# Will this change to a Trainium2 kernel pass its check?

The kernel runs 3 model parts in a row (unet, mamba780, pythia1b) on the 8 cores of one Trainium2 chip. It is written with Tile and Bass and kept as a source tree under src/, which a build step joins into one file. The check builds it, runs it in the instruction-level simulator with the race detector on, and compares the outputs with a reference. The source before the change passes.

## The change

~~~diff
--- a/src/common/kit.py
+++ b/src/common/kit.py
@@ -17,7 +17,7 @@
         self.pe, self.act, self.dve, self.pool = (tc.alloc_semaphore(f"{n}_at") for n in ("pe", "act", "dve", "pool"))
         self.par = [tc.alloc_semaphore(f"par{i}") for i in range(5)]
         self.ring = [tc.alloc_semaphore(f"ring{i}") for i in range(RING)]
-        self.sent, self.gone, self.settled = (tc.alloc_semaphore(n) for n in ("sent", "gone", "settled"))
+        self.sent, self.gone, self.rows, self.settled = (tc.alloc_semaphore(n) for n in ("sent", "gone", "rows", "settled"))
         self.recv = [tc.alloc_semaphore(f"recv{i}", fresh=True) for i in range(LANES)]
         self.credit = [tc.alloc_semaphore(f"credit{i}", fresh=True) for i in range(4)]
 def whole(tensor):
--- a/src/mamba/block.py
+++ b/src/mamba/block.py
@@ -14,10 +14,11 @@
     n = ssd.chunk(kit, n, 1, first)
     n = out.run(kit, n, 2, 7)
     n = ssd.values(kit, n, 1)
-    for b in (0, 1, 3):
-        n = handover.block(kit, n, b, (1, 2))
+    n = handover.block(kit, n, 0, (1, 2))
+    n = handover.block(kit, n, 1, (1, 2))
+    n = handover.block(kit, n, 3, (1, 2))
     g.wait_ge(s.act, n.act)
     exchange.grant(kit, 3, [m["Z0"], m["Z1"]])
     exchange.grant(kit, 0, [m["GP"]])
-    return n
+    return out.run(kit, n, 0, 0)
 
--- a/src/pythia/attn.py
+++ b/src/pythia/attn.py
@@ -9,7 +9,7 @@
         pe.wait_ge(s.ring[load % 8], 16 * (load // 8 + 1))
     pe.wait_ge(s.par[4], 16 * PARAM_LOADS)
     for t in range(16):
-        pe.wait_ge(s.dve, ready - 15 + t)
+        pe.wait_ge(s.dve, ready)
         g = slice(32 * (t % 4), 32 * (t % 4) + 32)
         for ps, a, b in halves:
             pe.matmul(ps[g], m["hA"][:, t], m["pqkv"][:, t, a:b], start=t < 4, stop=t >= 12 and t % 4 != 0)
@@ -72,7 +72,7 @@
 def softmax(kit, n):
     nc, m, s = kit.nc, kit.m, kit.s
     v, sx, p = nc.vector, m["sx"], m["pr"][:, 0:129]
-    v.wait_ge(s.dve, n.dve - 1)
+    v.wait_ge(s.dve, n.dve)
     v.tensor_reduce(sx[:, 0:1], m["sall"][:, 0:129], AX.X, ALU.max, negate=True).then_inc(s.dve)
     v.wait_ge(s.dve, n.dve + 1)
     v.tensor_scalar_mul(sx[:, 1:2], sx[:, 0:1], 0.0625).then_inc(s.dve)
--- a/src/pythia/block.py
+++ b/src/pythia/block.py
@@ -1,30 +1,29 @@
 from src.mamba import out, ssd
 from src.pythia import attn, ffn, final, norm
 def project(kit, n):
-    ready, decayed = n.dve + 24, []
+    ready, decayed = n.dve + 12, []
     def decays(kit, n):
         decayed.append(ssd.decays(kit, n, 2))
         return decayed[0]
     n = norm.run(kit, n, decays)
     n = ssd.links(kit, n, 2, decayed[0].act)
     n = attn.project(kit, n, ready)
-    return ffn.up(kit, n, ready + 16), n
+    return ffn.up(kit, n, ready + 4), n
 def attend(kit, n, qkv, values):
     up = n
     n = ssd.quadratic(kit, n, 2, values, qkv.dve)
     inside = n.pe
     n = attn.combine(kit, n, qkv.act, qkv.dve)
     combined = n.dve
+    n = ffn.hidden(kit, n, up.act, up.dve)
+    hid = n.act - 1
     n = ssd.gated(kit, n, 2, inside)
     gated = n.dve
     n = attn.scores(kit, n, combined)
     scored = n.pe
+    n = attn.turn(kit, n, scored)
+    n = attn.softmax(kit, n)
     n = ssd.turned(kit, n, 2, gated)
-    n = attn.turn(kit, n, scored)
-    n = ffn.hidden(kit, n, up.act, up.dve)
-    hid = n.act - 1
-    n = attn.softmax(kit, n)
-    n = out.run(kit, n, 0, 0)
     ffn.down(kit, hid)
     n = attn.weighted(kit, n)
     n = attn.values(kit, n, n.dve)
--- a/src/pythia/ffn.py
+++ b/src/pythia/ffn.py
@@ -7,7 +7,7 @@
     for load in range(UP, UP + 4):
         pe.wait_ge(s.ring[load % 8], 16 * (load // 8 + 1))
     for t in range(16):
-        pe.wait_ge(s.dve, ready - 15 + t)
+        pe.wait_ge(s.dve, ready)
         g = slice(32 * (t % 4), 32 * (t % 4) + 32)
         for i in range(2):
             mm = pe.matmul(kit.ps[(3, 7)[i]][g], m["hM"][:, t], m["pup"][:, t, 512 * i : 512 * i + 512], start=t < 4, stop=t >= 12)
--- a/src/pythia/final.py
+++ b/src/pythia/final.py
@@ -1,4 +1,5 @@
 from src.common import exchange
+from src.common import pe as pe_warm
 from src.common.kit import ALU
 from src.pythia.config import FIRST
 def send(kit, n):
@@ -13,6 +14,7 @@
     ps = kit.ps[5][:, 0:384].rearrange("p (c t) -> p c t", c=16)
     for lo, hi in ((0, 12), (12, 16)):
         pe.matmul(ps[:, lo:hi], m["identb"], m["xs"][:, lo % 12 : lo % 12 + hi - lo, FIRST:], start=lo == 0, stop=False)
+    pe_warm.warm(kit, 4, 10)
     pe.wait_ge(s.recv[0], 128)
     for r in range(8):
         mm = pe.matmul(kit.ps[5][:, 0:384], m["identb"], m["GP"][:, r], start=False, stop=r == 7)
--- a/src/pythia/norm.py
+++ b/src/pythia/norm.py
@@ -47,7 +47,6 @@
             pe.wait_ge(s.pool, n.pool + 1)
         else:
             pe.wait_ge(s.dve, n.dve + 5)
-        pe_warm.warm(kit, 5, 6)
         mm = pe.matmul(rows[:, i], st[:, col : col + 1].to_broadcast([32, 128]), m["identf"][R, R], start=True, stop=True)
     mm.then_inc(s.pe)
     v.wait_ge(s.act, n.act + 1)
@@ -56,10 +55,13 @@
     v.wait_ge(s.dve, n.dve + 7)
     v.tensor_tensor(m["xh"], m["xh"], rows[:, 1:2].to_broadcast([128, 12, 32]), ALU.mult).then_inc(s.dve)
     v.wait_ge(s.dve, n.dve + 8)
-    for name, gain, shift in (("hA", GA, BA), ("hM", GM, BM)):
-        for t in range(16):
-            g, b = (m["pp"][:, i + t : i + t + 1] for i in (gain, shift))
-            v.tensor_scalar(m[name][:, t], m["xh"][:, t % 12], g, b, ALU.mult, ALU.add).then_inc(s.dve)
-    pe_warm.warm(kit, 5, 8)
-    return then._replace(pe=then.pe + 1, dve=n.dve + 40, pool=n.pool + 1)
+    for k, (name, gain, shift) in enumerate((("hA", GA, BA), ("hM", GM, BM))):
+        for lo, hi in ((0, 12), (12, 16)):
+            x, width = m["xh"][:, lo % 12 : lo % 12 + hi - lo], hi - lo
+            g, b = (m["pp"][:, i + lo : i + hi].unsqueeze(2).to_broadcast([128, width, 32]) for i in (gain, shift))
+            v.tensor_tensor(m["xgain"][:, lo:hi], x, g, ALU.mult).then_inc(s.dve)
+            v.wait_ge(s.dve, n.dve + 9 + 4 * k + lo // 6)
+            v.tensor_tensor(m[name][:, lo:hi], m["xgain"][:, lo:hi], b, ALU.add).then_inc(s.dve)
+    pe_warm.warm(kit, 5, 4)
+    return then._replace(pe=then.pe + 1, dve=n.dve + 16, pool=n.pool + 1)
 
--- a/src/pythia/plan.py
+++ b/src/pythia/plan.py
@@ -20,6 +20,7 @@
     ("xs", 192704, (128, 12, 32), BF16, P_LN, P_END),
     ("hA", 68800, (128, 16, 32), BF16, P_LN, P_QKV),
     ("hM", 69824, (128, 16, 32), BF16, P_LN, P_FF),
+    ("xgain", 40960, (128, 16, 32), F32, P_LN, P_LN),
     ("lst", 211968, (128, 32), F32, P_LN, P_LN),
     ("qkvp", 199616, (128, 3, 256), BF16, P_QKV, P_QKV),
     ("rt", 59392, (128, 4, 2, 32), F32, P_QKV, P_QKV),
--- a/src/schedule.py
+++ b/src/schedule.py
@@ -37,8 +37,10 @@
     return cache.turn(kit, n, range(6), (2, 6))
 def settle(kit, n):
     g, s = kit.nc.gpsimd, kit.s
-    for lane, count in ((6, 64), (5, 64), (7, 16), (0, 128)):
+    for lane, count in ((5, 64), (6, 64), (7, 16)):
         g.wait_ge(s.recv[lane], count)
+        g.sem_inc(s.rows, 1)
+    g.wait_ge(s.recv[0], 128)
     g.wait_ge(s.sent, n.sent)
     g.wait_ge(s.gone, 16 * GRANTS)
     for i in range(8):
@@ -60,7 +62,7 @@
             stream.hold(kit, s.pe, n.pe - proj.PE_END + group)
             at = pythia_weights.rest(kit, name, at)
         n = block.scan(kit, n)
-        values = n.pool - 4
+        values = n.pool - 5
         rows = n
         n, qkv = pythia_block.project(kit, n)
         stream.hold(kit, s.pe, qkv.pe)
@@ -71,9 +73,11 @@
         done[s.pool, rows.pool] = [m["y0n"]]
         done[s.act, n.act] = done[s.dve, n.dve] = [m["orow"]]
         done[s.pool, n.pool] = []
-        done[s.settled, 1] = [ap for name, ap in m.items() if name not in ("y0n", "orow")] + kit.ps
+        for i, b in enumerate((2, 0, 1)):
+            done[s.rows, i + 1] = [m[f"Z{b}"]]
+        done[s.settled, 1] = [ap for name, ap in m.items() if name not in ("y0n", "orow", "Z0", "Z1", "Z2")] + kit.ps
     handover.store(kit)
-    for b in range(3):
+    for b in (2, 0, 1):
         out.store(kit, b)
     kit.nc.sync.dma_start(out=kit.outs[2], in_=m["orow"])
 
--- a/src/unet/attn.py
+++ b/src/unet/attn.py
@@ -2,85 +2,86 @@
 from src.common import exchange
 from src.common.kit import ACT, ALU, AX, N
 from src.unet.config import BK, BQ, BV, WK, WQ, WV
-PE_AT, ACT_AT, DVE_AT = (8, 12, 17, 22, 26), (8, 11, 15, 19, 21), (6, 12, 18, 24, 28)
 PE_END, ACT_END, DVE_END = 31, 24, 32
-S_AT = (4, 7, 11, 15, 20)
-O_AT = (12, 17, 22, 26, 30)
-M_AT = (15 + 1, 20 + 1, 25, 29, 31)
-MOUT_AT = (15, 19, 21, 23, 24)
-P_AT = (3, 4, 7, 8, 10, 11, 13, 14, 17, 18)
-MAX_AT = (2, 3, 4, 5, 8, 9, 14, 15, 20, 21)
-def scores(kit, n, b):
-    nc, m, s = kit.nc, kit.m, kit.s
-    for h in range(2):
-        rows = slice(64 * h, 64 * h + 64)
-        mm = nc.tensor.matmul(kit.ps[(2 + h, 6 + h)[b % 2]], m["q"][rows, 128 * b : 128 * b + 128], m["km"][rows, b // 4], start=True, stop=True)
-    mm.then_inc(s.pe)
+S_AT, T_AT = (4, 6, 8, 10, 13), (11, 15, 19, 23, 27)
+O_AT, M_AT = (14, 18, 22, 26, 30), (17, 21, 25, 29, 31)
+P_AT = (3, 4, 6, 7, 9, 10, 11, 12, 14, 15)
+TOUT_ACT, MOUT_AT = (13, 16, 18, 20, 22), (17, 19, 21, 23, 24)
+MAX_AT = (2, 3, 4, 5, 6, 7, 9, 10, 12, 13)
+TOUT_DVE, OOUT_AT = (11, 17, 21, 25, 29), (16, 20, 24, 28, 32)
+def banks(b):
+    return (6, 7) if b % 2 else (2, 3)
 def project_pe(kit, n):
     nc, m, s = kit.nc, kit.m, kit.s
     pe = nc.tensor
     def weights(first):
         for load in range(first, first + 3):
             pe.wait_ge(s.ring[load % 8], 16 * (load // 8 + 1))
-    def tiles(bank, w, lo, rhs, width):
+    def tiles(bank, w, lo, rhs, width, first=False):
         for t in range(10):
-            if bank == 0:
+            if first:
                 pe.wait_ge(s.dve, n.dve - 9 + t)
             mm = pe.matmul(kit.ps[bank][:, 0:width], m[w][:, t, lo : lo + 128], rhs(t), start=t == 0, stop=t == 9)
         mm.then_inc(s.pe)
-    def values(b):
-        for t in range(10):
-            ps = kit.ps[6 + b // 2][:, 256 * (b % 2) : 256 * (b % 2) + 256]
-            mm = pe.matmul(ps, m["hp"][:, t, 2 + 128 * b : 130 + 128 * b], m["wv"][:, t], start=t == 0, stop=t == 9)
-        return mm
+    def values(i):
+        for b in (2 * i, 2 * i + 1):
+            for t in range(10):
+                ps = kit.ps[4 + i][:, 256 * (b % 2) : 256 * (b % 2) + 256]
+                mm = pe.matmul(ps, m["hp"][:, t, 2 + 128 * b : 130 + 128 * b], m["wv"][:, t], start=t == 0, stop=t == 9)
+        mm.then_inc(s.pe)
     h = lambda t: m["hp"][:, t, 2:514]
     weights(WK)
     pe.wait_ge(s.act, n.act)
-    tiles(0, "wk", 0, h, 512)
+    tiles(0, "wk", 0, h, 512, True)
     weights(WQ)
     tiles(1, "wq", 0, h, 512)
     weights(WV)
     weights(WV + 3)
     values(0)
-    values(1).then_inc(s.pe)
     pe.wait_ge(s.act, n.act + 1)
     pe.wait_ge(s.dve, n.dve + 1)
     scores(kit, n, 0)
-    values(2)
-    values(3).then_inc(s.pe)
+    values(1)
+    scores(kit, n, 1)
     weights(WK + 3)
-    tiles(4, "wk", 128, h, 512)
-    pe.wait_ge(s.act, n.act + 5)
-    scores(kit, n, 1)
+    tiles(0, "wk", 128, h, 512)
+    pe.wait_ge(s.act, n.act + P_AT[1])
+    scores(kit, n, 2)
     weights(WQ + 3)
     pe.wait_ge(s.pool, n.pool + 2)
-    tiles(5, "wq", 128, lambda t: m["hx"][:, t], 128)
+    tiles(1, "wq", 128, lambda t: m["hx"][:, t], 128)
+    pe.wait_ge(s.act, n.act + P_AT[3])
+    scores(kit, n, 3)
+def scores(kit, n, b):
+    nc, m, s = kit.nc, kit.m, kit.s
+    for h in range(2):
+        rows = slice(64 * h, 64 * h + 64)
+        mm = nc.tensor.matmul(kit.ps[banks(b)[h]], m["q"][rows, 128 * b : 128 * b + 128], m["km"][rows, b // 4], start=True, stop=True)
+    mm.then_inc(s.pe)
 def attend_pe(kit, n):
     nc, m, s = kit.nc, kit.m, kit.s
     pe = nc.tensor
     def turn_mix(b):
-        pe.wait_ge(s.dve, n.dve + DVE_AT[b] + (6 if b < 3 else 4))
+        pe.wait_ge(s.dve, n.dve + OOUT_AT[b])
         pe.transpose(kit.psb(4 + b % 2)[:, 512:640], m["mixn"][:, b], m["identb"]).then_inc(s.pe)
     for b in range(5):
         for h in range(2):
             pe.wait_ge(s.act, n.act + P_AT[2 * b + h])
-            if b:
-                pe.wait_ge(*((s.dve, n.dve + DVE_AT[b - 1] + 1) if h else (s.act, n.act + ACT_AT[b - 1] + 1)))
+            if h:
+                pe.wait_ge(s.dve, n.dve + (TOUT_DVE[b - 1] if b else 8))
+            else:
+                pe.wait_ge(s.act, n.act + (TOUT_ACT[b - 1] if b else 8))
             for r in range(4):
                 part = slice(128 * r, 128 * r + 128)
-                mm = pe.transpose(kit.psb(h)[:, part], m["p"][:, (2 * b + h) % 4, part], m["identb"])
+                mm = pe.transpose(kit.psb(h)[:, part], m["p"][:, 2 * b + h, part], m["identb"])
             mm.then_inc(s.pe)
-        if b < 3:
-            pe.wait_ge(s.act, n.act + P_AT[2 * b + 1])
-            if b == 2:
-                pe.wait_ge(s.dve, n.dve + 6)
-            scores(kit, n, b + 2)
-        if b:
+        if b == 0:
+            pe.wait_ge(s.act, n.act + P_AT[5])
+            scores(kit, n, 4)
+        else:
             turn_mix(b - 1)
-        if b == 1:
-            pe.wait_ge(s.dve, n.dve + 6)
         for h in range(2):
-            pe.wait_ge(*((s.dve, n.dve + DVE_AT[b] + 1) if h else (s.act, n.act + ACT_AT[b] + 1)))
+            pe.wait_ge(*((s.dve, n.dve + TOUT_DVE[b]) if h else (s.act, n.act + TOUT_ACT[b])))
             lo = 128 * (b // 4) + 64 * h
             for r in range(4):
                 lhs = m["pT"][:, (2 * b + h) % 4, 128 * r : 128 * r + 128]
@@ -92,16 +93,15 @@
     a = nc.scalar
     def key(i, group):
         a.wait_ge(s.pe, n.pe + group)
-        a.activation(m["km"][:, i], kit.ps[4 * i], ACT.Identity, bias=m["po"][:, BK, i : i + 1]).then_inc(s.act)
+        a.activation(m["km"][:, i], kit.ps[0], ACT.Identity, bias=m["po"][:, BK, i : i + 1]).then_inc(s.act)
     def value(i, group):
         a.wait_ge(s.pe, n.pe + group)
-        a.copy(m["va"][:, 2 * i : 2 * i + 2].rearrange("p b c -> p (b c)"), kit.ps[6 + i]).then_inc(s.act)
+        a.copy(m["va"][:, 2 * i : 2 * i + 2].rearrange("p b c -> p (b c)"), kit.ps[4 + i]).then_inc(s.act)
     def exps(b):
-        for h in range(2):
-            u = 2 * b + h
+        sm = m["smax"]
+        for u in (2 * b, 2 * b + 1):
             a.wait_ge(s.dve, n.dve + MAX_AT[u])
-            sm = m["smax"]
-            a.activation(m["p"][:, u % 4], kit.ps[(2 + h, 6 + h)[b % 2]], ACT.Exp, bias=sm[:, u : u + 1], accum_out=sm[:, 10 + u : 11 + u]).then_inc(s.act)
+            a.activation(m["p"][:, u], kit.ps[banks(b)[u % 2]], ACT.Exp, bias=sm[:, u : u + 1], accum_out=sm[:, 10 + u : 11 + u]).then_inc(s.act)
     def mixed(b):
         a.wait_ge(s.pe, n.pe + M_AT[b])
         a.activation(m["hs"][:, 128 * b : 128 * b + 128], kit.psb(4 + b % 2)[:, 512:640], ACT.Identity, bias=m["po"][:, BV, b // 4 : b // 4 + 1]).then_inc(s.act)
@@ -109,15 +109,17 @@
     value(0, 3)
     exps(0)
     value(1, 5)
-    key(1, 6)
     exps(1)
+    key(1, 7)
+    exps(2)
+    exps(3)
     a.wait_ge(s.sent, n.sent)
     for b in range(5):
-        a.wait_ge(s.pe, n.pe + PE_AT[b] + 1)
+        a.wait_ge(s.pe, n.pe + T_AT[b])
         a.copy(m["pT"][:, 2 * b % 4], kit.psb(0)[:, 0:512]).then_inc(s.act)
-        if b < 3:
-            exps(b + 2)
-        if b:
+        if b == 0:
+            exps(4)
+        else:
             mixed(b - 1)
     mixed(4)
 def run_dve(kit, n):
@@ -126,25 +128,25 @@
     def query(i, group):
         v.wait_ge(s.pe, n.pe + group)
         width = (512, 128)[i]
-        v.tensor_scalar(m["q"][:, 512 * i : 512 * i + width], kit.ps[(1, 5)[i]][:, 0:width], m["po"][:, BQ, i : i + 1], 0.125, ALU.add, ALU.mult).then_inc(s.dve)
+        v.tensor_scalar(m["q"][:, 512 * i : 512 * i + width], kit.ps[1][:, 0:width], m["po"][:, BQ, i : i + 1], 0.125, ALU.add, ALU.mult).then_inc(s.dve)
     def maxima(b):
         v.wait_ge(s.pe, n.pe + S_AT[b])
         for h in range(2):
             u = 2 * b + h
-            v.tensor_reduce(sm[:, u : u + 1], kit.ps[(2 + h, 6 + h)[b % 2]], AX.X, ALU.max, negate=True).then_inc(s.dve)
+            v.tensor_reduce(sm[:, u : u + 1], kit.ps[banks(b)[h]], AX.X, ALU.max, negate=True).then_inc(s.dve)
     query(0, 2)
-    maxima(0)
-    maxima(1)
-    query(1, 8)
+    for b in range(3):
+        maxima(b)
+    query(1, 9)
+    maxima(3)
     for b in range(5):
-        at = n.dve + DVE_AT[b] + (3 if b < 3 else 1)
-        v.wait_ge(s.pe, n.pe + PE_AT[b] + 2)
+        v.wait_ge(s.pe, n.pe + T_AT[b] + 1)
         v.tensor_copy(m["pT"][:, (2 * b + 1) % 4], kit.psb(1)[:, 0:512]).then_inc(s.dve)
-        if b < 3:
-            maxima(b + 2)
+        if b == 0:
+            maxima(4)
         v.wait_ge(s.pe, n.pe + O_AT[b])
         v.reciprocal(sm[:, 20 + 2 * b : 22 + 2 * b], sm[:, 10 + 2 * b : 12 + 2 * b]).then_inc(s.dve)
-        v.wait_ge(s.dve, at + 1)
+        v.wait_ge(s.dve, n.dve + OOUT_AT[b] - 2)
         for h in range(2):
             cols = slice(64 * h, 64 * h + 64)
             v.tensor_scalar_mul(m["mixn"][:, b, cols], kit.ps[4 + b % 2][:, cols], sm[:, 20 + 2 * b + h : 21 + 2 * b + h]).then_inc(s.dve)
@@ -155,7 +157,7 @@
     exchange.grant(kit, 1, [m["Gm"]])
     for lo in (0, 5):
         g.tensor_copy(m["hx"][:, lo : lo + 5], m["hp"][:, lo : lo + 5, bass.ds(block * 128 + 2, 128)]).then_inc(s.pool)
-    g.wait_ge(s.pe, n.pe + 8)
+    g.wait_ge(s.pe, n.pe + 9)
     exchange.grant(kit, 2, [m["G0"]])
     g.wait_ge(s.credit[1], 16)
     for lane, (b, lo, hi) in enumerate(((1, 0, 256), (3, 256, 512), (4, 512, 640)), 2):
--- a/src/unet/plan.py
+++ b/src/unet/plan.py
@@ -4,7 +4,7 @@
 ROWS = [
     ("c1", 0, (128, 30, 160), BF16, U_IN, U_C1),
     ("c2", 9600, (128, 30, 160), BF16, U_IN, U_C2),
-    ("G", 19200, (128, 10, 512), BF16, U_IN, U_QKV),
+    ("G", 19200, (128, 10, 512), BF16, U_IN, U_C2),
     ("wq", 30720, (128, 10, 256), BF16, U_IN, U_QKV),
     ("wk", 35840, (128, 10, 256), BF16, U_IN, U_QKV),
     ("wv", 40960, (128, 10, 256), BF16, U_IN, U_QKV),
@@ -34,7 +34,7 @@
     ("q", 0, (128, 640), BF16, U_QKV, U_AT),
     ("km", 1280, (128, 2, 512), BF16, U_QKV, U_AT),
     ("va", 3328, (128, 4, 256), BF16, U_QKV, U_AT),
-    ("p", 5376, (128, 4, 512), BF16, U_AT, U_AT),
+    ("p", 15360, (128, 10, 512), BF16, U_AT, U_AT),
     ("pT", 9472, (128, 4, 512), BF16, U_AT, U_AT),
     ("mixn", 13568, (128, 5, 128), BF16, U_AT, U_O),
     ("smax", 14848, (128, 40), F32, U_AT, U_AT),
~~~

## Review

The change adds xgain, adds semaphore rows and reorders the PE, ACT and DVE queues. In which order do the stages run, and how do settle and the done table release memory?

~~~text
$ cat -n src/schedule.py | sed -n '1,78p'
1	from src.common import consts, exchange, pe, stream
2	from src.common.kit import N
3	from src.mamba import block, handover, out, prenorm, proj
4	from src.mamba import plan as mamba_plan
5	from src.mamba import weights as mamba_weights
6	from src.pythia import block as pythia_block
7	from src.pythia import cache, norm
8	from src.pythia import plan as pythia_plan
9	from src.pythia import weights as pythia_weights
10	from src.pythia.config import END, OUT, V
11	from src.unet import attn, conv, intake, output, weights
12	from src.unet import plan as unet_plan
13	GRANTS = 8
14	ROWS = [*consts.ROWS, *unet_plan.ROWS, *mamba_plan.ROWS, *pythia_plan.ROWS]
15	def early_loads(kit):
16	    recv = kit.s.recv
17	    weights.convs(kit)
18	    stream.hold(kit, recv[2], 64)
19	    weights.projections(kit, "kq")
20	    stream.hold(kit, recv[2], 112)
21	    weights.projections(kit, "v")
22	    at = mamba_weights.run(kit)
23	    stream.hold(kit, recv[4], 16)
24	    pythia_weights.cache(kit, "pK", at)
25	    stream.hold(kit, recv[5], 48)
26	    pythia_weights.cache(kit, "pV", V)
27	    pythia_weights.first(kit)
28	def unet(kit, n):
29	    n = consts.build(kit, n)
30	    early_loads(kit)
31	    n = intake.run(kit, n)
32	    n = conv.first(kit, n, mamba_weights.params)
33	    n = conv.second(kit, n, pythia_weights.parameters)
34	    n = attn.run(kit, n)
35	    pe.warm(kit, 2, 16)
36	    n = output.run(kit, n)
37	    return cache.turn(kit, n, range(6), (2, 6))
38	def settle(kit, n):
39	    g, s = kit.nc.gpsimd, kit.s
40	    for lane, count in ((6, 64), (5, 64), (7, 16), (0, 128)):
41	        g.wait_ge(s.recv[lane], count)
42	    g.wait_ge(s.sent, n.sent)
43	    g.wait_ge(s.gone, 16 * GRANTS)
44	    for i in range(8):
45	        g.wait_ge(s.ring[i], 16 * ((END - 1 - i) // 8 + 1))
46	    g.sem_inc(s.settled, 1)
47	def run(kit):
48	    s, m, done = kit.s, kit.m, {}
49	    with kit.tc.tile_critical(name="all", done=done):
50	        n = unet(kit, N())
51	        turned = n.pe
52	        n = norm.setup(kit, n, 4)
53	        n = prenorm.setup(kit, n)
54	        pe.warm(kit, 1, 20)
55	        n = block.project(kit, n)
56	        stream.hold(kit, s.pe, turned)
57	        at = pythia_weights.rest(kit, "pwo", OUT)
58	        at = pythia_weights.rest(kit, "pdB", at)
59	        for name, group in (("pdA", 8), ("pdC", 17)):
60	            stream.hold(kit, s.pe, n.pe - proj.PE_END + group)
61	            at = pythia_weights.rest(kit, name, at)
62	        n = block.scan(kit, n)
63	        values = n.pool - 4
64	        rows = n
65	        n, qkv = pythia_block.project(kit, n)
66	        stream.hold(kit, s.pe, qkv.pe)
67	        pythia_weights.rest(kit, "pdD", at)
68	        n = pythia_block.attend(kit, n, qkv, values)
69	        settle(kit, n)
70	        done[s.act, rows.act] = [m["y0n"]]
71	        done[s.pool, rows.pool] = [m["y0n"]]
72	        done[s.act, n.act] = done[s.dve, n.dve] = [m["orow"]]
73	        done[s.pool, n.pool] = []
74	        done[s.settled, 1] = [ap for name, ap in m.items() if name not in ("y0n", "orow")] + kit.ps
75	    handover.store(kit)
76	    for b in range(3):
77	        out.store(kit, b)
78	    kit.nc.sync.dma_start(out=kit.outs[2], in_=m["orow"])
~~~

src/schedule.py shows settle waiting on recv and ring before line 46, and done releasing tiles by semaphore counts. One hazard is xgain at byte 40960 in stage P_LN. Mamba tiles may lie at the same bytes. Which rows of src/mamba/plan.py lie at bytes 40960 to 43008, and until which stage?

~~~text
$ cat -n src/mamba/plan.py | sed -n '1,62p'
1	from src.common.arena import BF16, F32, M_OUT, M_PRE, M_PROJ, M_SSD, P_AT, P_END, U_IN, U_O
2	D = 168064
3	S = 5120
4	V = 69824
5	C = 209312
6	ROWS = [
7	    ("mz", 51200, (128, 12, 392), BF16, U_IN, M_PROJ),
8	    ("mu", 60608, (128, 12, 384), BF16, U_IN, M_PROJ),
9	    ("mpg", V, (128, 12, 256), BF16, U_IN, M_PROJ),
10	    ("mwo", 76928, (128, 24, 192), BF16, U_IN, M_OUT),
11	    ("G0", 30720, (128, 10, 512), BF16, U_O, M_SSD),
12	    ("y0n", D, (128, 4, 1536), BF16, M_SSD, P_END),
13	    ("xg", D + 12288, (128, 12, 384), BF16, M_PRE, M_PROJ),
14	    ("up", D + 21504, (128, 5, 388), BF16, M_PROJ, M_PROJ),
15	    ("uS", D + 25408, (128, 5, 384), BF16, M_PROJ, P_AT),
16	    ("sz", D + 29248, (128, 3, 384), BF16, M_PROJ, P_AT),
17	    ("rbc", D + 31552, (128, 384), F32, M_PRE, M_PROJ),
18	    ("t1", D + 33088, (128, 384), F32, M_SSD, P_AT),
19	    ("yb", D + 34624, (128, 384), BF16, M_SSD, P_AT),
20	    ("sqb", 40960, (128, 10, 384), BF16, M_PRE, M_PRE),
21	    ("dup", D, (128, 384), BF16, M_PRE, M_PRE),
22	    ("dg", 0, (128, 20, 128), BF16, M_PRE, M_PROJ),
23	    ("gob", 50912, (128, 3), BF16, U_IN, P_AT),
24	    ("mrows", 50560, (128, 128), BF16, U_IN, M_PRE),
25	    ("pm", S, (128, 36), F32, M_PRE, P_AT),
26	    ("rst", S + 160, (128, 3), F32, M_PRE, M_PROJ),
27	    ("mrs", S + 192, (128, 3, 2), F32, M_OUT, P_AT),
28	    ("dtb", 50816, (128, 6), BF16, U_IN, M_PROJ),
29	    ("alog", 50848, (128, 6), BF16, U_IN, M_PROJ),
30	    ("skp", 50880, (128, 6), BF16, U_IN, P_AT),
31	    ("aneg", S + 320, (128, 6), F32, M_PRE, M_PROJ),
32	    ("wts", S + 352, (128, 10), BF16, M_PRE, M_PRE),
33	    ("dx", S + 384, (128, 3, 6), F32, M_PROJ, M_PROJ),
34	    ("dl", S + 480, (128, 3, 6), F32, M_PROJ, M_PROJ),
35	    ("dt", S + 576, (128, 3, 6), F32, M_PROJ, P_AT),
36	    ("dA", S + 672, (128, 3, 6), F32, M_PROJ, M_SSD),
37	    ("lr", S + 768, (128, 3, 6), F32, M_PROJ, M_SSD),
38	    ("nlr", S + 864, (128, 3, 6), F32, M_PROJ, P_AT),
39	    ("elr", S + 960, (128, 3, 6), F32, M_PROJ, P_AT),
40	    ("dte", S + 1056, (128, 3, 6), F32, M_PROJ, M_SSD),
41	    ("ec", S + 1152, (128, 3, 6), F32, M_PROJ, P_AT),
42	    ("dAb", C, (128, 2, 18), BF16, M_PROJ, P_AT),
43	    ("trib", C + 96, (128, 128), BF16, U_IN, P_AT),
44	    ("vT", S + 1312, (128, 3, 384), BF16, M_PROJ, P_AT),
45	    ("vdt", S + 3616, (128, 3, 384), BF16, M_PROJ, P_AT),
46	    ("vs", S + 5920, (128, 3, 384), BF16, M_PROJ, P_AT),
47	    ("fd", S + 8224, (128, 6, 128), BF16, M_PROJ, P_AT),
48	    ("lk", 47136, (128, 2, 6, 128), BF16, M_PROJ, P_AT),
49	    ("vde", V, (128, 2, 384), BF16, M_SSD, M_SSD),
50	    ("pn", V + 1536, (128, 2, 128), BF16, M_SSD, M_SSD),
51	    ("gT", V + 2048, (128, 3, 128), BF16, M_SSD, P_AT),
52	    ("H", V + 2816, (128, 2, 384), BF16, M_SSD, P_AT),
53	    ("ys", V + 4352, (128, 3, 400), BF16, M_SSD, P_AT),
54	    ("Y2", 40960, (128, 8, 386), BF16, M_PROJ, M_OUT),
55	    ("Y0", D + 12288, (128, 8, 386), BF16, M_SSD, P_AT),
56	    ("Y1", D + 18464, (128, 8, 386), BF16, M_SSD, P_AT),
57	    ("xres", C + 352, (128, 3, 192), BF16, M_SSD, P_AT),
58	    ("yo", C + 1504, (128, 3, 192), BF16, M_SSD, P_AT),
59	    ("Z2", 27648, (128, 8, 192), BF16, M_OUT, P_END),
60	    ("Z0", 30720, (128, 8, 192), BF16, M_OUT, P_END),
61	    ("Z1", 0, (128, 8, 192), BF16, M_OUT, P_END),
62	]
~~~

The plan shows xgain would take the 2048 bytes from 40960, where Y2 and sqb lie. out.run now runs for block 0 at the end of scan, ahead of the norm stage. What does src/mamba/out.py wait for and count?

~~~text
$ cat -n src/mamba/out.py | sed -n '1,35p'
1	from src.common import exchange
2	from src.common.kit import ALU, AX
3	from src.common.arena import F32
4	from src.mamba.config import COLS, EPS, WO
5	from src.mamba.ssd import LANE
6	GATHERED = {2: 32, 0: 32, 1: 144}
7	ZLANE = {2: 5, 0: 6, 1: 7}
8	def run(kit, n, b, bank):
9	    nc, m, s = kit.nc, kit.m, kit.s
10	    v, pe, g = nc.vector, nc.tensor, nc.gpsimd
11	    Y, r, ps = m[f"Y{b}"], m["mrs"][:, b], kit.ps[bank][:, 0:COLS]
12	    v.wait_ge(s.recv[LANE[b]], GATHERED[b])
13	    sums = Y[:, :, 384:386].bitcast(F32).rearrange("p r one -> p (r one)")
14	    v.tensor_reduce(r[:, 0:1], sums, AX.X, ALU.add).then_inc(s.dve)
15	    v.wait_ge(s.dve, n.dve + 1)
16	    v.tensor_scalar(r[:, 0:1], r[:, 0:1], 1.0 / 3072.0, EPS, ALU.mult, ALU.add).then_inc(s.dve)
17	    g.wait_ge(s.dve, n.dve + 2)
18	    g.tensor_tensor(r[:, 1:2], r[:, 0:1], m["mhalf"], ALU.pow).then_inc(s.pool)
19	    pe.wait_ge(s.recv[LANE[b]], GATHERED[b])
20	    pe.wait_ge(s.ring[WO % 8], 16 * (WO // 8 + 1))
21	    pe.wait_ge(s.dve, n.dve)
22	    pe.wait_ge(s.act, n.act)
23	    for k in range(24):
24	        lhs = Y[:, k // 3, 128 * (k % 3) : 128 * (k % 3) + 128]
25	        mm = pe.matmul(ps, lhs, m["mwo"][:, k], start=k == 0, stop=k == 23)
26	    mm.then_inc(s.pe)
27	    v.wait_ge(s.pool, n.pool + 1)
28	    v.wait_ge(s.pe, n.pe + 1)
29	    v.scalar_tensor_tensor(m["yo"][:, b], ps, r[:, 1:2], m["xres"][:, b], ALU.mult, ALU.add).then_inc(s.dve)
30	    g.wait_ge(*((s.credit[2], 32) if b == 2 else (s.credit[3], 16)))
31	    g.wait_ge(s.dve, n.dve + 3)
32	    exchange.send(kit, ZLANE[b], m[f"Z{b}"], m["yo"][:, b])
33	    return n._replace(pe=n.pe + 1, dve=n.dve + 3, pool=n.pool + 1, sent=n.sent + 16)
34	def store(kit, b):
35	    kit.nc.sync.dma_start(out=kit.outs[1][128 * b : 128 * b + 128], in_=kit.m[f"Z{b}"].rearrange("p r c -> p (r c)"))
~~~

The grants of Z0, Z1 and GP stand before the moved out.run in the changed scan. Which calls does src/mamba/block.py make before them?

~~~text
$ cat -n src/mamba/block.py | sed -n '1,22p'
1	from src.common import exchange
2	from src.mamba import handover, out, prenorm, proj, ssd
3	def project(kit, n):
4	    xg_at = n.dve + 2
5	    n = prenorm.run(kit, n)
6	    return proj.run(kit, n, xg_at)
7	def scan(kit, n):
8	    m, s, g = kit.m, kit.s, kit.nc.gpsimd
9	    n = ssd.states(kit, n)
10	    n = ssd.chunk(kit, n, 0, n.pool)
11	    n = ssd.values(kit, n, 0)
12	    first = n.pool
13	    n = handover.block(kit, n, 2, (1, 2))
14	    n = ssd.chunk(kit, n, 1, first)
15	    n = out.run(kit, n, 2, 7)
16	    n = ssd.values(kit, n, 1)
17	    for b in (0, 1, 3):
18	        n = handover.block(kit, n, b, (1, 2))
19	    g.wait_ge(s.act, n.act)
20	    exchange.grant(kit, 3, [m["Z0"], m["Z1"]])
21	    exchange.grant(kit, 0, [m["GP"]])
22	    return n
~~~

attend in src/pythia/block.py is reordered by the change, and project there gets new counts. What is the old order in full, up to the last lines?

~~~text
$ cat -n src/pythia/block.py | sed -n '1,34p'
1	from src.mamba import out, ssd
2	from src.pythia import attn, ffn, final, norm
3	def project(kit, n):
4	    ready, decayed = n.dve + 24, []
5	    def decays(kit, n):
6	        decayed.append(ssd.decays(kit, n, 2))
7	        return decayed[0]
8	    n = norm.run(kit, n, decays)
9	    n = ssd.links(kit, n, 2, decayed[0].act)
10	    n = attn.project(kit, n, ready)
11	    return ffn.up(kit, n, ready + 16), n
12	def attend(kit, n, qkv, values):
13	    up = n
14	    n = ssd.quadratic(kit, n, 2, values, qkv.dve)
15	    inside = n.pe
16	    n = attn.combine(kit, n, qkv.act, qkv.dve)
17	    combined = n.dve
18	    n = ssd.gated(kit, n, 2, inside)
19	    gated = n.dve
20	    n = attn.scores(kit, n, combined)
21	    scored = n.pe
22	    n = ssd.turned(kit, n, 2, gated)
23	    n = attn.turn(kit, n, scored)
24	    n = ffn.hidden(kit, n, up.act, up.dve)
25	    hid = n.act - 1
26	    n = attn.softmax(kit, n)
27	    n = out.run(kit, n, 0, 0)
28	    ffn.down(kit, hid)
29	    n = attn.weighted(kit, n)
30	    n = attn.values(kit, n, n.dve)
31	    n = ffn.attended(kit, n, n.dve)
32	    n = final.send(kit, n)
33	    n = out.run(kit, n, 1, 0)
34	    return final.finish(kit, n)
~~~

The reordered softmax, turn and hidden use counts carried in n. What does each function of src/pythia/attn.py wait for and return at lines 1 to 75?

~~~text
$ cat -n src/pythia/attn.py | sed -n '1,75p'
1	from src.common.kit import ACT, ALU, AX
2	from src.pythia.config import FIRST, QKV, V
3	from src.pythia.weights import PARAM_LOADS
4	def project(kit, n, ready):
5	    nc, m, s = kit.nc, kit.m, kit.s
6	    v, pe = nc.vector, nc.tensor
7	    halves = ((kit.ps[5], 0, 512), (kit.ps[6][:, 0:256], 512, 768))
8	    for load in range(QKV, QKV + 3):
9	        pe.wait_ge(s.ring[load % 8], 16 * (load // 8 + 1))
10	    pe.wait_ge(s.par[4], 16 * PARAM_LOADS)
11	    for t in range(16):
12	        pe.wait_ge(s.dve, ready - 15 + t)
13	        g = slice(32 * (t % 4), 32 * (t % 4) + 32)
14	        for ps, a, b in halves:
15	            pe.matmul(ps[g], m["hA"][:, t], m["pqkv"][:, t, a:b], start=t < 4, stop=t >= 12 and t % 4 != 0)
16	    for ps, a, b in halves:
17	        mm = pe.matmul(ps[0:32], m["ones"][0:1, 0:32], m["brow"][:, a:b], start=False, stop=True)
18	    mm.then_inc(s.pe)
19	    qk = kit.ps[5].rearrange("p (i e) -> p i e", i=2)
20	    lo, hi = qk[:, :, 0:32], qk[:, :, 32:64]
21	    cos, sin = (m["cs"][:, i : i + 1].to_broadcast([128, 2, 32]) for i in range(2))
22	    v.wait_ge(s.pe, n.pe + 1)
23	    for i, (a, b) in enumerate(((lo, cos), (hi, sin), (hi, cos), (lo, sin))):
24	        v.tensor_tensor(m["rt"][:, i], a, b, ALU.mult).then_inc(s.dve)
25	    v.tensor_copy(m["qkvp"][:, 0:2, 64:256], qk[:, :, 64:256]).then_inc(s.dve)
26	    v.wait_ge(s.dve, n.dve + 4)
27	    v.tensor_tensor(m["qkvp"][:, 0:2, 0:32], m["rt"][:, 0], m["rt"][:, 1], ALU.subtract).then_inc(s.dve)
28	    v.tensor_tensor(m["qkvp"][:, 0:2, 32:64], m["rt"][:, 2], m["rt"][:, 3], ALU.add).then_inc(s.dve)
29	    nc.scalar.wait_ge(s.pe, n.pe + 1)
30	    nc.scalar.copy(m["qkvp"][:, 2], kit.ps[6][:, 0:256]).then_inc(s.act)
31	    return n._replace(pe=n.pe + 1, act=n.act + 1, dve=n.dve + 7)
32	def combine(kit, n, act, dve):
33	    nc, m, s = kit.nc, kit.m, kit.s
34	    v = nc.vector
35	    flat, ps = m["qkvp"].rearrange("p k e -> p (k e)"), kit.ps[4][:, 0:192]
36	    nc.tensor.wait_ge(s.act, act)
37	    nc.tensor.wait_ge(s.dve, dve)
38	    for i in range(6):
39	        mm = nc.tensor.matmul(ps[:, 32 * i : 32 * i + 32], flat[:, 128 * i : 128 * i + 128], m["sel4b"], start=True, stop=True)
40	    mm.then_inc(s.pe)
41	    v.wait_ge(s.pe, n.pe + 1)
42	    v.tensor_copy(m["qT"], ps[:, 0:64].rearrange("p (e t) -> p e t", e=2)).then_inc(s.dve)
43	    v.tensor_copy(m["qkvT"].rearrange("p k t -> p (k t)"), ps).then_inc(s.dve)
44	    v.memset(m["s32"], 0.0).then_inc(s.dve)
45	    v.wait_ge(s.dve, n.dve + 2)
46	    v.tensor_tensor(m["prod"], m["qkvT"][:, 0:2], m["qkvT"][:, 2:4], ALU.mult).then_inc(s.dve)
47	    return n._replace(pe=n.pe + 1, dve=n.dve + 4)
48	def scores(kit, n, dve):
49	    nc, m, s = kit.nc, kit.m, kit.s
50	    pe, out = nc.tensor, kit.ps[5][:, 0:32]
51	    pe.wait_ge(s.dve, dve - 3)
52	    for b in range(24):
53	        t = FIRST + b
54	        for e in range(2):
55	            pe.matmul(out[:, t : t + 1], m["KT"][:, b, e], m["qT"][:, e, t : t + 1], start=e == 0, stop=e == 1)
56	    pe.wait_ge(s.dve, dve)
57	    for e in range(2):
58	        mm = pe.matmul(kit.ps[6][0:32, 256:257], m["prod"][:, e], m["onesf"][:, 0:1], start=e == 0, stop=e == 1)
59	    mm.then_inc(s.pe)
60	    return n._replace(pe=n.pe + 1)
61	def turn(kit, n, scored):
62	    nc, m, s = kit.nc, kit.m, kit.s
63	    v = nc.vector
64	    v.wait_ge(s.pe, scored)
65	    v.tensor_copy(m["s32"][:, FIRST:], kit.ps[5][:, FIRST:32]).then_inc(s.dve)
66	    nc.tensor.wait_ge(s.dve, n.dve + 1)
67	    nc.tensor.transpose(kit.ps[6][0:32, 0:128], m["s32"], m["identf"]).then_inc(s.pe)
68	    v.wait_ge(s.pe, n.pe + 1)
69	    v.tensor_copy(m["sall"][:, 0:128], kit.ps[6][0:32, 0:128]).then_inc(s.dve)
70	    v.tensor_copy(m["sall"][:, 128:129], kit.ps[6][0:32, 256:257]).then_inc(s.dve)
71	    return n._replace(pe=n.pe + 1, dve=n.dve + 3)
72	def softmax(kit, n):
73	    nc, m, s = kit.nc, kit.m, kit.s
74	    v, sx, p = nc.vector, m["sx"], m["pr"][:, 0:129]
75	    v.wait_ge(s.dve, n.dve - 1)
~~~

hidden moves ahead of gated, scores and turn, and out.run(0, 0) into scan. Which banks, counts and lanes does src/mamba/ssd.py use?

~~~text
$ cat -n src/mamba/ssd.py | sed -n '1,80p'
1	from src.common import exchange
2	from src.common.arena import F32
3	from src.common.kit import ACT, ALU
4	from src.mamba import proj
5	from src.mamba.config import ORDER
6	LANE = {2: 3, 0: 4, 1: 2}
7	INSIDE, BEFORE, DECAY, TURNED = (0, 5, 0), (3, None, 2), (None, (1, 2), (1, 2)), (4, 4, 3)
8	def wide(col):
9	    return col.unsqueeze(2).to_broadcast([128, 6, 64])
10	def heads(ap):
11	    return ap.rearrange("p (h e) -> p h e", h=6)
12	def states(kit, n):
13	    nc, m, s = kit.nc, kit.m, kit.s
14	    v = nc.vector
15	    nc.tensor.wait_ge(s.act, n.act)
16	    nc.tensor.wait_ge(s.dve, n.dve)
17	    for b in range(2):
18	        mm = nc.tensor.matmul(kit.ps[6 + b][:, 0:384], m["pn"][:, b], m["vde"][:, b], start=True, stop=True)
19	    mm.then_inc(s.pe)
20	    v.wait_ge(s.pe, n.pe + 1)
21	    v.tensor_tensor(heads(m["t1"]), heads(kit.ps[6][:, 0:384]), wide(m["ec"][:, 1]), ALU.mult).then_inc(s.dve)
22	    v.wait_ge(s.dve, n.dve + 1)
23	    v.tensor_tensor(m["H"][:, 1], m["t1"], kit.ps[7][:, 0:384], ALU.add).then_inc(s.dve)
24	    nc.scalar.wait_ge(s.dve, n.dve + 1)
25	    nc.scalar.copy(m["H"][:, 0], kit.ps[6][:, 0:384]).then_inc(s.act)
26	    return n._replace(pe=n.pe + 1, act=n.act + 1, dve=n.dve + 2)
27	def values(kit, n, b):
28	    g, m, s = kit.nc.gpsimd, kit.m, kit.s
29	    g.tensor_tensor(heads(m["vdt"][:, b]), heads(m["vT"][:, b]), wide(m["dt"][:, b]), ALU.mult).then_inc(s.pool)
30	    proj.skip(kit, b, slice(0, 384), 0, 6)
31	    return n._replace(pool=n.pool + 2)
32	def decays(kit, n, i):
33	    s, b = kit.s, ORDER[i]
34	    kit.nc.tensor.wait_ge(s.act, n.act)
35	    kit.nc.tensor.wait_ge(s.dve, n.dve)
36	    proj.decays(kit, DECAY[i], b)
37	    kit.nc.scalar.wait_ge(s.dve, n.dve)
38	    proj.fades(kit, n, b, (1, 2), DECAY[i])
39	    return n._replace(pe=n.pe + 2, act=n.act + 6)
40	def links(kit, n, i, act):
41	    proj.links(kit, ORDER[i], i % 2, act - 6)
42	    return n._replace(dve=n.dve + 6)
43	def quadratic(kit, n, i, values_at, links_at):
44	    nc, m, s = kit.nc, kit.m, kit.s
45	    pe, b = nc.tensor, ORDER[i]
46	    inside = kit.ps[INSIDE[i]][:, 0:384]
47	    pe.wait_ge(s.pool, values_at)
48	    pe.wait_ge(s.dve, links_at)
49	    pe.matmul(inside, m["identb"], m["vs"][:, b], start=True, stop=False)
50	    for h in range(6):
51	        part = slice(64 * h, 64 * h + 64)
52	        mm = pe.matmul(inside[:, part], m["lk"][:, i % 2, h], m["vdt"][:, b, part], start=False, stop=h == 5)
53	    mm.then_inc(s.pe)
54	    if b:
55	        pe.matmul(kit.ps[BEFORE[i]][:, 0:384], m["uS"][:, 4, 128 * b : 128 * b + 128], m["H"][:, b - 1], start=True, stop=True).then_inc(s.pe)
56	    return n._replace(pe=n.pe + (2 if b else 1))
57	def gated(kit, n, i, group):
58	    v, m, s = kit.nc.vector, kit.m, kit.s
59	    b = ORDER[i]
60	    inside = kit.ps[INSIDE[i]][:, 0:384]
61	    v.wait_ge(s.pe, group)
62	    if b:
63	        v.tensor_tensor(heads(m["t1"]), heads(kit.ps[BEFORE[i]][:, 0:384]), wide(m["elr"][:, b]), ALU.mult).then_inc(s.dve)
64	        v.wait_ge(s.dve, n.dve + 1)
65	        v.tensor_tensor(m["t1"], m["t1"], inside, ALU.add).then_inc(s.dve)
66	        v.wait_ge(s.dve, n.dve + 2)
67	        v.tensor_tensor(m["yb"], m["t1"], m["sz"][:, b], ALU.mult).then_inc(s.dve)
68	    else:
69	        v.tensor_tensor(m["yb"], inside, m["sz"][:, b], ALU.mult).then_inc(s.dve)
70	    return n._replace(dve=n.dve + (3 if b else 1))
71	def turned(kit, n, i, gated_at):
72	    nc, m, s = kit.nc, kit.m, kit.s
73	    pe, v, g, b = nc.tensor, nc.vector, nc.gpsimd, ORDER[i]
74	    ys = m["ys"][:, i]
75	    nc.scalar.wait_ge(s.dve, gated_at)
76	    nc.scalar.activation(m["t1"], m["yb"], ACT.Square, accum_out=ys[:, 384:386].bitcast(F32)).then_inc(s.act)
77	    pe.wait_ge(s.dve, gated_at)
78	    ps = kit.psb(TURNED[i])
79	    for k in range(3):
80	        mm = pe.transpose(ps[:, 128 * k : 128 * k + 128], m["yb"][:, k::3], m["identb"])
~~~

hidden is moved up in attend, and down now comes right after turned. Which banks, tiles and counts does src/pythia/ffn.py use?

~~~text
$ cat -n src/pythia/ffn.py | sed -n '1,68p'
1	from src.common.kit import ACT, ALU
2	from src.pythia.config import BU, DOWN, FIRST, OUT, UP
3	BANKS = (1, 2, 3, 7)
4	def up(kit, n, ready):
5	    nc, m, s = kit.nc, kit.m, kit.s
6	    pe = nc.tensor
7	    for load in range(UP, UP + 4):
8	        pe.wait_ge(s.ring[load % 8], 16 * (load // 8 + 1))
9	    for t in range(16):
10	        pe.wait_ge(s.dve, ready - 15 + t)
11	        g = slice(32 * (t % 4), 32 * (t % 4) + 32)
12	        for i in range(2):
13	            mm = pe.matmul(kit.ps[(3, 7)[i]][g], m["hM"][:, t], m["pup"][:, t, 512 * i : 512 * i + 512], start=t < 4, stop=t >= 12)
14	    mm.then_inc(s.pe)
15	    nc.vector.wait_ge(s.pe, n.pe + 1)
16	    nc.vector.tensor_copy(m["upS"][:, 0:512], kit.ps[3]).then_inc(s.dve)
17	    nc.scalar.wait_ge(s.pe, n.pe + 1)
18	    nc.scalar.copy(m["upS"][:, 512:1024], kit.ps[7]).then_inc(s.act)
19	    return n._replace(pe=n.pe + 1, act=n.act + 1, dve=n.dve + 1)
20	def hidden(kit, n, act, dve):
21	    nc, m, s = kit.nc, kit.m, kit.s
22	    ps = kit.ps[1][:, 0:256]
23	    nc.tensor.wait_ge(s.act, act)
24	    nc.tensor.wait_ge(s.dve, dve)
25	    for k in range(8):
26	        mm = nc.tensor.matmul(ps[:, 32 * k : 32 * k + 32], m["upS"][:, 128 * k : 128 * k + 128], m["sel4b"], start=True, stop=True)
27	    mm.then_inc(s.pe)
28	    bias = m["pp"][:, BU : BU + 8].unsqueeze(2).to_broadcast([128, 8, 32])
29	    nc.vector.wait_ge(s.pe, n.pe + 1)
30	    nc.vector.tensor_tensor(m["pre"], ps.rearrange("p (k t) -> p k t", k=8), bias, ALU.add).then_inc(s.dve)
31	    nc.scalar.wait_ge(s.dve, n.dve + 1)
32	    nc.scalar.activation(m["hid"], m["pre"], ACT.Gelu_apprx_tanh).then_inc(s.act)
33	    nc.scalar.activation(m["sx"][:, 4:5], m["mhalf"][0:32], ACT.Exp).then_inc(s.act)
34	    return n._replace(pe=n.pe + 1, act=n.act + 2, dve=n.dve + 1)
35	def product(kit, i, lhs, rhs, last):
36	    g = slice(32 * (i % 4), 32 * (i % 4) + 32)
37	    for k, bank in enumerate(BANKS):
38	        mm = kit.nc.tensor.matmul(kit.ps[bank][g], lhs, rhs[:, 512 * k : 512 * k + 512], start=i < 4, stop=last)
39	    return mm
40	def down(kit, act):
41	    pe, m, s = kit.nc.tensor, kit.m, kit.s
42	    for load in range(DOWN, DOWN + 4):
43	        pe.wait_ge(s.ring[load % 8], 16 * (load // 8 + 1))
44	    pe.wait_ge(s.act, act)
45	    rows = [m[name][:, k] for name, count in (("pdA", 2), ("pdB", 1), ("pdC", 2), ("pdD", 3)) for k in range(count)]
46	    for k in range(8):
47	        product(kit, k, m["hid"][:, k], rows[k], k in (6, 7))
48	def attended(kit, n, dve):
49	    nc, m, s = kit.nc, kit.m, kit.s
50	    pe = nc.tensor
51	    pe.wait_ge(s.ring[OUT % 8], 16 * (OUT // 8 + 1))
52	    pe.wait_ge(s.dve, dve)
53	    for e in range(2):
54	        mm = product(kit, 8 + e, m["mixT"][:, e], m["pwo"][:, e], True)
55	    mm.then_inc(s.pe)
56	    for k, bank in enumerate(BANKS):
57	        out = m["dsb"][:, 512 * k : 512 * k + 512]
58	        engine = (nc.vector, nc.scalar)[k % 2]
59	        engine.wait_ge(s.pe, n.pe + 1)
60	        (nc.scalar.copy(out, kit.ps[bank]).then_inc(s.act) if k % 2 else nc.vector.tensor_copy(out, kit.ps[bank]).then_inc(s.dve))
61	    for c in range(16):
62	        if c % 4 == 0:
63	            pe.wait_ge(*((s.act, n.act + c // 8 + 1) if c // 4 % 2 else (s.dve, n.dve + c // 8 + 1)))
64	        mm = pe.matmul(kit.ps[4][:, 32 * c : 32 * c + 32], m["dsb"][:, 128 * c : 128 * c + 128], m["sel4b"], start=True, stop=True)
65	    mm.then_inc(s.pe)
66	    nc.vector.wait_ge(s.pe, n.pe + 2)
67	    nc.vector.tensor_copy(m["part"], kit.ps[4].rearrange("p (c t) -> p c t", c=16)[:, :, FIRST:]).then_inc(s.dve)
68	    return n._replace(pe=n.pe + 2, act=n.act + 2, dve=n.dve + 3)
~~~

The new xgain operations replace 32 DVE operations in src/pythia/norm.py. Which counts, banks and tiles come before them in that file?

~~~text
$ cat -n src/pythia/norm.py | sed -n '1,64p'
1	from src.common import params
2	from src.common import pe as pe_warm
3	from src.common.kit import ALU
4	from src.pythia.config import BA, BD, BM, BO, EPS, GA, GM
5	from src.pythia.weights import PARAM_LOADS
6	R = slice(96, 128)
7	def setup(kit, n, bank):
8	    nc, m, s = kit.nc, kit.m, kit.s
9	    nc.tensor.wait_ge(s.par[4], 16 * PARAM_LOADS)
10	    nc.tensor.wait_ge(s.dve, n.dve)
11	    nc.tensor.wait_ge(s.act, n.act)
12	    params.turn(kit, m["prows"][0:104], kit.psb(bank)[:, 0:104]).then_inc(s.pe)
13	    nc.vector.wait_ge(s.pe, n.pe + 1)
14	    nc.vector.tensor_copy(m["pp"][:, 0:104], kit.psb(bank)[:, 0:104]).then_inc(s.dve)
15	    nc.vector.wait_ge(s.dve, n.dve + 1)
16	    nc.vector.tensor_tensor(m["bsum"], m["pp"][:, BO : BO + 16], m["pp"][:, BD : BD + 16], ALU.add).then_inc(s.dve)
17	    return n._replace(pe=n.pe + 1, dve=n.dve + 2)
18	def run(kit, n, between):
19	    nc, m, s = kit.nc, kit.m, kit.s
20	    v, pe = nc.vector, nc.tensor
21	    x, st = m["Z2"].rearrange("p r c -> p (r c)")[R], m["lst"][R]
22	    for engine in (v, pe):
23	        engine.wait_ge(s.recv[5], 64)
24	    raw = kit.psb(3)[:, 0:384]
25	    pe.wait_ge(s.dve, n.dve)
26	    pe.wait_ge(s.act, n.act)
27	    for t in range(12):
28	        mm = pe.transpose(raw[:, 32 * t : 32 * t + 32], x[:, 128 * t : 128 * t + 128], m["identb"][R, R])
29	    mm.then_inc(s.pe)
30	    nc.scalar.wait_ge(s.pe, n.pe + 1)
31	    nc.scalar.copy(m["xs"], raw.rearrange("p (t k) -> p t k", k=32)).then_inc(s.act)
32	    then = between(kit, n._replace(pe=n.pe + 1, act=n.act + 1))
33	    for i in range(3):
34	        v.bn_stats(st[:, 6 * i : 6 * i + 6], x[:, 512 * i : 512 * i + 512]).then_inc(s.dve)
35	    v.wait_ge(s.dve, n.dve + 1)
36	    v.tensor_copy(st[:, 18:24], st[:, 0:6]).then_inc(s.dve)
37	    v.wait_ge(s.dve, n.dve + 4)
38	    v.bn_aggr(st[:, 24:26], st[:, 0:24]).then_inc(s.dve)
39	    v.wait_ge(s.dve, n.dve + 5)
40	    v.tensor_scalar_add(st[:, 26:27], st[:, 25:26], EPS).then_inc(s.dve)
41	    nc.gpsimd.wait_ge(s.pool, n.pool)
42	    nc.gpsimd.wait_ge(s.dve, n.dve + 6)
43	    nc.gpsimd.tensor_tensor(st[:, 27:28], st[:, 26:27], m["mhalf"][R], ALU.pow).then_inc(s.pool)
44	    rows = kit.ps[4][:, 0:64].rearrange("p (i k) -> p i k", i=2)
45	    for i, col in enumerate((24, 27)):
46	        if i:
47	            pe.wait_ge(s.pool, n.pool + 1)
48	        else:
49	            pe.wait_ge(s.dve, n.dve + 5)
50	        pe_warm.warm(kit, 5, 6)
51	        mm = pe.matmul(rows[:, i], st[:, col : col + 1].to_broadcast([32, 128]), m["identf"][R, R], start=True, stop=True)
52	    mm.then_inc(s.pe)
53	    v.wait_ge(s.act, n.act + 1)
54	    v.wait_ge(s.pe, then.pe + 1)
55	    v.tensor_tensor(m["xh"], m["xs"], rows[:, 0:1].to_broadcast([128, 12, 32]), ALU.subtract).then_inc(s.dve)
56	    v.wait_ge(s.dve, n.dve + 7)
57	    v.tensor_tensor(m["xh"], m["xh"], rows[:, 1:2].to_broadcast([128, 12, 32]), ALU.mult).then_inc(s.dve)
58	    v.wait_ge(s.dve, n.dve + 8)
59	    for name, gain, shift in (("hA", GA, BA), ("hM", GM, BM)):
60	        for t in range(16):
61	            g, b = (m["pp"][:, i + t : i + t + 1] for i in (gain, shift))
62	            v.tensor_scalar(m[name][:, t], m["xh"][:, t % 12], g, b, ALU.mult, ALU.add).then_inc(s.dve)
63	    pe_warm.warm(kit, 5, 8)
64	    return then._replace(pe=then.pe + 1, dve=n.dve + 40, pool=n.pool + 1)
~~~

hidden writes columns 0 to 255 of bank 1. The open hazard is bank 3: TURNED[2] is 3, BANKS in ffn.py holds 3, and the moved out.run stood between turned and down with waits on n.dve and n.act. Who reads psb(3) at lines 80 to 97 of src/mamba/ssd.py, and does PE wait for it?

~~~text
$ cat -n src/mamba/ssd.py | sed -n '78,97p'
78	    ps = kit.psb(TURNED[i])
79	    for k in range(3):
80	        mm = pe.transpose(ps[:, 128 * k : 128 * k + 128], m["yb"][:, k::3], m["identb"])
81	    mm.then_inc(s.pe)
82	    v.wait_ge(s.pe, n.pe + 1)
83	    for k in range(3):
84	        part = slice(128 * k, 128 * k + 128)
85	        v.tensor_scalar_mul(ys[:, part], ps[:, part], m["gob"][:, k : k + 1]).then_inc(s.dve)
86	    g.wait_ge(s.credit[1], 32)
87	    g.wait_ge(s.act, n.act + 1)
88	    g.wait_ge(s.dve, n.dve + 3)
89	    exchange.send(kit, LANE[b], m[f"Y{b}"].bitcast(F32), ys[:, 0:386].bitcast(F32))
90	    return n._replace(pe=n.pe + 1, act=n.act + 1, dve=n.dve + 3, sent=n.sent + 16)
91	def chunk(kit, n, i, values_at):
92	    if i:
93	        n = decays(kit, n, i)
94	        n = links(kit, n, i, n.act)
95	    n = quadratic(kit, n, i, values_at, n.dve)
96	    n = gated(kit, n, i, n.pe)
97	    return turned(kit, n, i, n.dve)
~~~

src/mamba/ssd.py lines 82 to 85 show DVE reading psb(3) after the transposes, and lines 71 to 90 have no later PE wait. Hazards left include that bank and the new rows entries of done. down also waits on ring loads, which could order PE behind DVE. Where in src/ are DOWN, the ring waits and the holds set?

~~~text
$ grep -rnE 'DOWN|s\.ring|stream\.hold|def hold|ORDER =|def warm' src
src/mamba/proj.py:10:        kit.nc.tensor.wait_ge(kit.s.ring[load % 8], 16 * (load // 8 + 1))
src/mamba/config.py:13:ORDER = (2, 0, 1)
src/mamba/out.py:20:    pe.wait_ge(s.ring[WO % 8], 16 * (WO // 8 + 1))
src/pythia/config.py:20:K, V, QKV, UP, OUT, DOWN, END = 57, 58, 59, 62, 66, 67, 71
src/pythia/attn.py:9:        pe.wait_ge(s.ring[load % 8], 16 * (load // 8 + 1))
src/pythia/attn.py:101:    nc.tensor.wait_ge(s.ring[V % 8], 16 * (V // 8 + 1))
src/pythia/ffn.py:2:from src.pythia.config import BU, DOWN, FIRST, OUT, UP
src/pythia/ffn.py:8:        pe.wait_ge(s.ring[load % 8], 16 * (load // 8 + 1))
src/pythia/ffn.py:42:    for load in range(DOWN, DOWN + 4):
src/pythia/ffn.py:43:        pe.wait_ge(s.ring[load % 8], 16 * (load // 8 + 1))
src/pythia/ffn.py:51:    pe.wait_ge(s.ring[OUT % 8], 16 * (OUT // 8 + 1))
src/pythia/cache.py:5:    nc.tensor.wait_ge(s.ring[K % 8], 16 * (K // 8 + 1))
src/schedule.py:18:    stream.hold(kit, recv[2], 64)
src/schedule.py:20:    stream.hold(kit, recv[2], 112)
src/schedule.py:23:    stream.hold(kit, recv[4], 16)
src/schedule.py:25:    stream.hold(kit, recv[5], 48)
src/schedule.py:45:        g.wait_ge(s.ring[i], 16 * ((END - 1 - i) // 8 + 1))
src/schedule.py:56:        stream.hold(kit, s.pe, turned)
src/schedule.py:60:            stream.hold(kit, s.pe, n.pe - proj.PE_END + group)
src/schedule.py:66:        stream.hold(kit, s.pe, qkv.pe)
src/common/stream.py:2:def hold(kit, sem, value):
src/common/stream.py:5:    q, ring = engine or kit.nc.sync, kit.s.ring
src/common/pe.py:1:def warm(kit, bank, count):
src/unet/intake.py:13:    nc.tensor.wait_ge(s.ring[X], 16)
src/unet/output.py:11:    pe.wait_ge(s.ring[WO % 8], 16 * (WO // 8 + 1))
src/unet/attn.py:24:            pe.wait_ge(s.ring[load % 8], 16 * (load // 8 + 1))
src/unet/conv.py:54:        pe.wait_ge(s.ring[(load + i) % 8], 16 * ((load + i) // 8 + 1))
src/unet/weights.py:31:        stream.hold(kit, kit.s.recv[lane], 32)
~~~

src/pythia/config.py line 20 puts DOWN at 67 and END at 71, so down's ring waits are for loads 67 to 70 and not DVE work. rows matches lanes 5, 6 and 7. Bank 3 stays unguarded between the DVE reads in turned and the first writes of down. Does the check report a race there?

## Verdict

1. xgain: Y2's PE reads end before out.py line 28. The waits 9, 11, 13, 15 fit, and the new ready counts, n.dve + 12 for hA and n.dve + 16 for hM, match. Closed.
2. out.run(0, 0) in scan: Y0 leaves in chunk 1 (ORDER 2, 0, 1). Z0 and Z1 are granted before credit[3] is awaited, and n.pool - 5 accounts for its Pool increment. Closed.
3. rows: counts 1, 2, 3 follow lanes 5, 6, 7, which carry Z2, Z0, Z1. Closed.
4. Bank 3: TURNED[2] is 3, so turned(2) transposes into psb(3) and DVE reads it (ssd.py lines 82 to 85). down writes banks 1, 2, 3, 7. Before, attn.turn (line 66) and out.run (out.py line 21) made PE wait for later DVE counts in between. Now turn precedes turned, and out.run is gone. down waits for ring loads 67 to 70 and hid, an ACT count reached before turned's own ACT work. Nothing orders PE's write after DVE's read. This weighs most and fires: a data race on bank 3.

Forecast: data race.

## The check

~~~text
tile_stack_unet_mamba780_pythia1b.py: 36 modules, 1863 lines
E   concourse.bass_interp.WorkerRaceCondition: Worker process crashed during simulation: 1 (exit code 1), 2 (exit code 1), 3 (exit code 1), 4 (exit code 1), 5 (exit code 1), 6 (exit code 1), 7 (exit code 1), 8 (exit code 1)
E   Worker 1 raised bass_rust.PsumBankConflict: PSUM bank conflict (core 0): DVE READ(bank3) and the earlier PE WRITE(bank3) both use PSUM bank 3, partitions 0-31, and nothing orders them: the earlier instruction is PE instruction #1085 and engine DVE is only synchronized with PE instructions through #1066. Two engines may not access one 2048-byte PSUM bank within the same 32-partition quadrant at the same time, reads included and whether or not their bytes overlap (here partitions 0-31 on PE and 0-127 on DVE): the bank is one single-ported RAM per partition and the hardware does not arbitrate. On trn2 the NEFF runs to completion and NRT reports TRAINIUM_NC_ERROR_TYPE_PSUM_COLLISION (NRT_EXEC_COMPLETED_WITH_ERR, code 1004), a colliding read can return corrupted data and a colliding Activation or DVE write is mostly dropped; measured for every pairing of a PE write, an Activation read or write and a DVE read or write in one block, clean across quadrants and across banks. Order the two with a semaphore wait, or put them on different banks. (neuron-cc's scheduler fences such pairs, in a
E   Prior Instruction I-2662 :  PE Matmult out=[dt.float32@bank3_set:[[512, 32], [1, 512]]] in=[dt.bfloat16@timed_kernel/pdC_205_set+3072:[[4096, 128], [1, 512]], dt.bfloat16@timed_kernel/hid_231_set+128:[[256, 128], [1, 32]]] start_tensor_calc=False stop_tensor_calc=False tile_size=(128, 32) tile_position=(0, 0)  layer=timed_kernel
E   Current Instruction I-2632 : DVE TensorScalarPtr wait:S[pe_at]>=114 out=[dt.bfloat16@timed_kernel/ys_188_set+800:[[1200, 128], [1, 128]]] in=[dt.bfloat16@bank3_set:[[1024, 128], [1, 128]], dt.bfloat16@timed_kernel/gob_158_set:[[3, 128], [1, 1]]] op0=AluOpType.mult reverse0=False op1=AluOpType.bypass reverse1=False apply_transpose=False is_tensor_scalar_addr=False is_scalar_tensor_tensor=False is_tensor_tensor_scan=False negate_second_output=False  update:S[dve_at]++1 layer=timed_kernel
E   Prior WRITE AP: PhysicalAccessPattern(ap=[[512, 32], [1, 512]], offset=0, dtype=dt.float32, dynamic_ap_info=None, memref='bank3', memsetref='bank3_set', shape_register=None, bass_ap=None)
E   Current READ AP: PhysicalAccessPattern(ap=[[1024, 128], [1, 128]], offset=0, dtype=dt.bfloat16, dynamic_ap_info=None, memref='bank3', memsetref='bank3_set', shape_register=None, bass_ap=None)
E   Prior Instruction Traceback:
E     File "test_sim_stack_unet_mamba780_pythia1b.py", line 1161, in test_tile_stack_unet_mamba780_pythia1b
E       _rtest()
E     File "test_sim_stack_unet_mamba780_pythia1b.py", line 867, in test_tile_stack_unet_mamba780_pythia1b
E       _ret = tile_stack_unet_mamba780_pythia1b_kernel(tc, ins, outs)
E     File "src/main.py:10, in tile_stack_unet_mamba780_pythia1b_kernel
E       schedule__run(kit)
E     File "src/schedule.py:70, in schedule__run
E       n = pythia_block__attend(kit, n, qkv, values)
E     File "src/pythia/block.py:27, in pythia_block__attend
E       pythia_ffn__down(kit, hid)
E     File "src/pythia/ffn.py:47, in pythia_ffn__down
E       pythia_ffn__product(kit, k, m["hid"][:, k], rows[k], k in (6, 7))
E     File "src/pythia/ffn.py:38, in pythia_ffn__product
E       mm = kit.nc.tensor.matmul(kit.ps[bank][g], lhs, rhs[:, 512 * k : 512 * k + 512], start=i < 4, stop=last)
E   Current Instruction Traceback:
E     File "test_sim_stack_unet_mamba780_pythia1b.py", line 1161, in test_tile_stack_unet_mamba780_pythia1b
E       _rtest()
E     File "test_sim_stack_unet_mamba780_pythia1b.py", line 867, in test_tile_stack_unet_mamba780_pythia1b
E       _ret = tile_stack_unet_mamba780_pythia1b_kernel(tc, ins, outs)
E     File "src/main.py:10, in tile_stack_unet_mamba780_pythia1b_kernel
E       schedule__run(kit)
E     File "src/schedule.py:70, in schedule__run
E       n = pythia_block__attend(kit, n, qkv, values)
E     File "src/pythia/block.py:26, in pythia_block__attend
E       n = mamba_ssd__turned(kit, n, 2, gated)
E     File "src/mamba/ssd.py:85, in mamba_ssd__turned
E       v.tensor_scalar_mul(ys[:, part], ps[:, part], m["gob"][:, k : k + 1]).then_inc(s.dve)
E   (The other workers' errors are in this exception's `raised`, and on stderr.)
1 failed
~~~

## Finding the cause

The check names bank 3: the PE matmul of down at src/pythia/ffn.py line 38 met the DVE read of turned at src/mamba/ssd.py line 85. A free bank for turned(2) would end the overlap. Where does src/ use TURNED, and which lines use bank 4?

~~~text
$ grep -rnE 'TURNED|ps\[4\]|psb\(4\)|warm\(kit, 4|norm\.setup' src
src/mamba/ssd.py:7:INSIDE, BEFORE, DECAY, TURNED = (0, 5, 0), (3, None, 2), (None, (1, 2), (1, 2)), (4, 4, 3)
src/mamba/ssd.py:78:    ps = kit.psb(TURNED[i])
src/pythia/norm.py:44:    rows = kit.ps[4][:, 0:64].rearrange("p (i k) -> p i k", i=2)
src/pythia/final.py:17:    pe_warm.warm(kit, 4, 10)
src/pythia/attn.py:35:    flat, ps = m["qkvp"].rearrange("p k e -> p (k e)"), kit.ps[4][:, 0:192]
src/pythia/ffn.py:64:        mm = pe.matmul(kit.ps[4][:, 32 * c : 32 * c + 32], m["dsb"][:, 128 * c : 128 * c + 128], m["sel4b"], start=True, stop=True)
src/pythia/ffn.py:67:    nc.vector.tensor_copy(m["part"], kit.ps[4].rearrange("p (c t) -> p c t", c=16)[:, :, FIRST:]).then_inc(s.dve)
src/schedule.py:54:        n = norm.setup(kit, n, 4)
src/schedule.py:55:        n = prenorm.setup(kit, n)
~~~

The grep shows the lines that use TURNED and some of those that use bank 4; the computed indices of src/unet/attn.py, such as 4 + b % 2, are not matched. The patch must fit the order of attend in the changed source. In which order do combine, scores, turn, turned, down and weighted stand in src/pythia/block.py now?

~~~text
$ cat -n src/pythia/block.py | sed -n '1,33p'
1	from src.mamba import out, ssd
2	from src.pythia import attn, ffn, final, norm
3	def project(kit, n):
4	    ready, decayed = n.dve + 12, []
5	    def decays(kit, n):
6	        decayed.append(ssd.decays(kit, n, 2))
7	        return decayed[0]
8	    n = norm.run(kit, n, decays)
9	    n = ssd.links(kit, n, 2, decayed[0].act)
10	    n = attn.project(kit, n, ready)
11	    return ffn.up(kit, n, ready + 4), n
12	def attend(kit, n, qkv, values):
13	    up = n
14	    n = ssd.quadratic(kit, n, 2, values, qkv.dve)
15	    inside = n.pe
16	    n = attn.combine(kit, n, qkv.act, qkv.dve)
17	    combined = n.dve
18	    n = ffn.hidden(kit, n, up.act, up.dve)
19	    hid = n.act - 1
20	    n = ssd.gated(kit, n, 2, inside)
21	    gated = n.dve
22	    n = attn.scores(kit, n, combined)
23	    scored = n.pe
24	    n = attn.turn(kit, n, scored)
25	    n = attn.softmax(kit, n)
26	    n = ssd.turned(kit, n, 2, gated)
27	    ffn.down(kit, hid)
28	    n = attn.weighted(kit, n)
29	    n = attn.values(kit, n, n.dve)
30	    n = ffn.attended(kit, n, n.dve)
31	    n = final.send(kit, n)
32	    n = out.run(kit, n, 1, 0)
33	    return final.finish(kit, n)
~~~

The grep answers that TURNED is used only at src/mamba/ssd.py lines 7 and 78, and shows bank 4 in combine, norm, attended and the new warm call of src/pythia/final.py. src/pythia/block.py lines 16 to 30 put combine before turned(2) and attended after it. Does turned(2) on bank 4 let the changed kernel pass?

The message names bank 3: PE's Matmult of down (src/pythia/ffn.py line 38) and the DVE read in turned (src/mamba/ssd.py line 85). TURNED[2] is 3 and BANKS in ffn.py contains 3. The change moved turned(2) behind turn and softmax and took out.run(0, 0) from before down, so the PE waits of turn and out.run no longer stand between them. PE goes from the transposes straight into down, which waits for ring loads and for hid, an earlier ACT count, while DVE still reads. Bank 4 is free then: combine's copies are covered by the wait in scores (attn.py line 56), and attended writes bank 4 only after weighted waited for n.dve, which includes turned's three reads.

~~~diff
--- a/src/mamba/ssd.py
+++ b/src/mamba/ssd.py
@@ -4,7 +4,7 @@
 from src.mamba import proj
 from src.mamba.config import ORDER
 LANE = {2: 3, 0: 4, 1: 2}
-INSIDE, BEFORE, DECAY, TURNED = (0, 5, 0), (3, None, 2), (None, (1, 2), (1, 2)), (4, 4, 3)
+INSIDE, BEFORE, DECAY, TURNED = (0, 5, 0), (3, None, 2), (None, (1, 2), (1, 2)), (4, 4, 4)
 def wide(col):
     return col.unsqueeze(2).to_broadcast([128, 6, 64])
 def heads(ap):
~~~

The bank 3 conflict should disappear, since turned(2) then uses bank 4, which down leaves alone, and the waits in scores and weighted order its neighbours there. The kernel likely passes; a second conflict in the later code of finish remains possible.

~~~text
tile_stack_unet_mamba780_pythia1b.py: 36 modules, 1863 lines
Relative error of output 0 in the simulator: 3.719e-03
Relative error of output 1 in the simulator: 5.310e-03
Relative error of output 2 in the simulator: 6.141e-03
1 passed
~~~

## Why

The change put attn.turn ahead of turned(2) in src/pythia/block.py and moved out.run(0, 0) into scan in src/mamba/block.py. Both had stood between turned(2) and down, with PE waits on s.dve counts that included turned's three DVE reads. Afterwards PE went from turned's transposes in bank 3 into down, which also writes bank 3 and waits for ring loads and hid, an earlier ACT count. The failing run reported a PsumBankConflict between that PE write and the DVE read at src/mamba/ssd.py line 85. Setting TURNED[2] to 4 was the whole patch, and that run passed; no run restored either moved call alone.

With turned(2) and down sharing bank 3, the kernel passed with those PE waits between them and failed without them; with turned(2) on bank 4, the changed kernel passed.

Read before the verdict: src/schedule.py:1-78, src/mamba/plan.py:1-62, src/mamba/out.py:1-35, src/mamba/block.py:1-22, src/pythia/block.py:1-34, src/pythia/attn.py:1-75, src/mamba/ssd.py:1-80, src/pythia/ffn.py:1-68, src/pythia/norm.py:1-64, src/mamba/ssd.py:78-97.
